# Will this change to a Trainium2 kernel pass its check?

The kernel runs 3 model parts in a row (ditl, santa, persimmon) on the 8 cores of one Trainium2 chip. It is written with Tile and Bass and kept as a source tree under src/, which a build step joins into one file. The check builds it, runs it in the instruction-level simulator with the race detector on, and compares the outputs with a reference. The source before the change passes.

## The change

~~~diff
--- a/src/common/norm.py
+++ b/src/common/norm.py
@@ -1,7 +1,7 @@
 from src.common.types import ADD, BF16, MUL, POW, SUB
 def stats(nc, s, x, work, i):
     return s.dve.up(nc.vector.bn_stats(out=work[:, 6 * i : 6 * i + 6], in_=x))
-def normalise(nc, s, out, x, work, groups, eps, minus_half, rows=slice(0, 128), between=None):
+def normalise(nc, s, out, x, work, groups, eps, minus_half, rows=slice(0, 128)):
     w, at = work[rows], 6 * groups
     nc.vector.wait_ge(s.dve.sem, s.dve.n)
     n = s.dve.up(nc.vector.bn_aggr(out=w[:, at : at + 2], in_=w[:, :at]))
@@ -10,8 +10,6 @@
     nc.gpsimd.wait_ge(s.dve.sem, n)
     r = w[:, at + 3 : at + 4]
     n = s.pool.up(nc.gpsimd.tensor_tensor(out=r, in0=w[:, at + 2 : at + 3], in1=minus_half[rows], op=POW))
-    if between:
-        between()
     nc.vector.wait_ge(s.pool.sem, n)
     return [s.dve.up(nc.vector.tensor_scalar(out=out[:, i * 512 : (i + 1) * 512], in0=part, scalar1=w[:, at : at + 1], scalar2=r, op0=SUB, op1=MUL))
             for i, part in enumerate(x)]
--- a/src/ditl/attention.py
+++ b/src/ditl/attention.py
@@ -2,7 +2,7 @@
 from src.common.section import section
 from src.common.types import BF16, MUL
 from src.ditl import config as cfg
-from src.ditl import qkv
+from src.ditl import mod, qkv
 def unit(env, m, g, h):
     nc, c, index = env.nc, env.consts, 2 * g + h
     lo, free = 64 * h, 64 - 64 * h
@@ -50,7 +50,12 @@
 def run(env, m):
     c = env.consts
     with section(env, "a_attention") as s:
-        Pipeline(env, s, cfg.SCALE).run([unit(env, m, g, h) for g in range(2) for h in range(2)], lambda: qkv.last(env, m, s))
+        ps, late = env.arena.bank(7), []
+        early = {
+            (0, 2): lambda: late.append(mod.partial(env, m, s, 1, ps[:, 264:296], ps[:, 296:424])) or next(late[0]),
+            (0, 4): lambda: next(late[0], None),
+        }
+        Pipeline(env, s, cfg.SCALE).run([unit(env, m, g, h) for g in range(2) for h in range(2)], lambda: qkv.last(env, m, s), early)
         s.free(s.pe, m.q, m.k, m.v, m.pt, m.mw, m.mixq, c.ident, *env.arena.banks(*range(8)))
         s.free(s.dve, m.q, m.mw, m.rec, m.mixq, c.blocks, *env.arena.banks(*range(8)))
         s.free(s.act, m.pt, *env.arena.banks(*range(8)))
--- a/src/ditl/layer.py
+++ b/src/ditl/layer.py
@@ -19,7 +19,6 @@
     for name in ("b_mod", "b_up"):
         pack.load(nc.sync, name, env.ins["ditl_" + name])
     bias.load(nc.sync, m.brow, [env.ins[name][:] for name in ("ditl_b_o", "ditl_b_down")])
-    weights.mod(env, 1)
     return pack
 def attention_half(env):
     nc, tc = env.nc, env.tc
@@ -39,17 +38,17 @@
         qkv.fold(env, m, 1)
         pack.turn(nc, env.arena.bank(7), c.ident)
         pack.out(nc, m.bmod[:], "b_mod", "b_up")
-        mod.compute(env, m, 1, 0)
-        exchange.gather(cc, 3, m.z1[:], m.part1[:], "R i f -> S R (i f)")
-        warm.up(env, 5, 7, 1)
+        warm.up(env, 8, 7)
         qkv.first(env, m)
         consts.build_sums(env)
         qkv.second(env, m)
         env.stream.hold()
+        weights.mod(env, 1)
         weights.out(env)
         weights.up(env, range(0, 8))
         mod.load_gates(env, m)
         attention.run(env, m)
+        exchange.gather(cc, 3, m.z1[:], m.part1[:], "R i f -> S R (i f)")
         for g, mix in enumerate((m.mix0, m.mix1)):
             exchange.scatter(cc, 4, m.mixes[:, :, g, :], mix[:], "R p (S i) -> S p R i", wait=g == 1, acquire=m.mixes[:])
         mod.columns(env, m, 1)
--- a/src/ditl/ln.py
+++ b/src/ditl/ln.py
@@ -8,17 +8,17 @@
     with section(env, "a_ln1") as s:
         for i in range(2):
             norm.stats(nc, s, m.x[:, i * 512 : (i + 1) * 512], m.work, i)
-        part = mod.partial(env, m, s, 0)
-        ready = norm.normalise(nc, s, m.xn[:], norm.chunks(m.x), m.work, 2, cfg.EPS, c.minus_half, between=lambda: next(part))[-1]
-        next(part, None)
+        ready = norm.normalise(nc, s, m.xn[:], norm.chunks(m.x), m.work, 2, cfg.EPS, c.minus_half)[-1]
+        for _ in mod.partial(env, m, s, 0, a.bank(0), a.bank(1)[:, 0:128]):
+            pass
         one, two = norm.turn(nc, s, norm.places(env, 2, 8), [m.xn[:, k:1024:8] for k in range(8)], c.ident[:], [ready] * 2)
         for i, (eng, up, n, lo, hi, copy) in enumerate(((nc.vector, s.dve, one, 0, 5, nc.vector.tensor_copy), (nc.scalar, s.act, two, 5, 8, nc.scalar.copy))):
             eng.wait_ge(s.pe.sem, n)
             src = a.bank(2 + i).bitcast(BF16)[:, 0 : (hi - lo) * 128].rearrange("p (k g i) -> p g k i", k=hi - lo, g=2)
             up.up(copy(m.xt[:, :, lo:hi, :], src))
-        s.free(s.dve, m.x, m.xn, m.work, m.xt, c.minus_half, *a.banks(2))
+        s.free(s.dve, m.x, m.xn, m.work, m.xt, c.minus_half, *a.banks(0, 2))
         s.free(s.act, m.xt, *a.banks(2))
-        s.free(s.pe, c.ident, m.xn, *a.banks(2))
+        s.free(s.pe, c.ident, m.xn, *a.banks(0, 2))
         s.free(s.pool, m.work, c.minus_half)
 def second(env, m, s):
     nc, c = env.nc, env.consts
--- a/src/ditl/mod.py
+++ b/src/ditl/mod.py
@@ -16,23 +16,19 @@
     nc.vector.tensor_tensor(out=m.srow[:], in0=m.th[:], in1=m.cond[:], op=MUL)
     nc.tensor.matmul(ps, m.srow[:], c.ones[0:1, 0:1], start=True, stop=True)
     nc.vector.tensor_copy(m.sc[:], ps)
-def partial(env, m, s, part):
+def partial(env, m, s, part, ps, t):
     nc, c, n, w = env.nc, env.consts, TILES[part], env.stream.get(f"a_mod{part}")
-    ps, t, rows = env.arena.bank(0), env.arena.bank(1), (m.part0, m.part1)[part]
+    rows = (m.part0, m.part1)[part]
     for i in range(n):
         last = nc.tensor.matmul(ps[:, i : i + 1], w[:, i * 128 : (i + 1) * 128], m.sc[:], start=True, stop=True)
     nc.vector.wait_ge(s.pe.sem, s.pe.up(last))
     nc.tensor.wait_ge(s.dve.sem, s.dve.up(nc.vector.tensor_copy(m.own[:, 0:n], ps[:, 0:n])))
-    k = s.pe.up(nc.tensor.transpose(t[0:n, 0:128], m.own[:, 0:n], c.ident32[:]))
-    s.free(s.pe, w, m.sc, m.own, c.ident32, *env.arena.banks(0))
+    k = s.pe.up(nc.tensor.transpose(t[0:n], m.own[:, 0:n], c.ident32[:]))
+    s.free(s.pe, w, m.sc, m.own, c.ident32)
     yield
     nc.vector.wait_ge(s.pe.sem, k)
-    s.dve.up(nc.vector.tensor_copy(rows[:], t[0:n, 0:128]))
-    s.free(s.dve, m.own, rows, *env.arena.banks(0))
-def compute(env, m, part, which):
-    with section(env, f"a_mod{part}", which) as s:
-        for _ in partial(env, m, s, part):
-            pass
+    s.dve.up(nc.vector.tensor_copy(rows[:], t[0:n]))
+    s.free(s.dve, m.own, rows)
 def first_columns(env, m, s, ps):
     nc, c = env.nc, env.consts
     for h in range(2):
--- a/src/ditl/pipeline.py
+++ b/src/ditl/pipeline.py
@@ -38,7 +38,7 @@
             nc.vector.wait_ge(s.pe.sem, s.pe.up(last))
             unit.norm(s, self.out(k))
             self.late = (unit, self.out(k), s.dve.n) if unit.after else None
-    def run(self, units, early):
+    def run(self, units, early, steps):
         nc, s = self.nc, self.s
         for step in range(8):
             self.score(units, 0, step)
@@ -63,6 +63,8 @@
                 if before:
                     self.weigh(units, *before)
                 before = (k, j, self.freed[b])
+                if (k, j) in steps:
+                    steps[k, j]()
                 if j == 2 and self.late:
                     late, bank, count = self.late
                     late.after(s, bank, count)
--- a/src/ditl/weights.py
+++ b/src/ditl/weights.py
@@ -1,7 +1,7 @@
 from src.common.weights import tiled
 def mod(env, part):
     cols = (slice(0, 2048), slice(2048, 6144))[part]
-    env.stream.load(f"a_mod{part}", [128, cols.stop - cols.start], lambda t: [(t[:], env.ins["ditl_w_mod"][:, cols])], slot=part)
+    env.stream.load(f"a_mod{part}", [128, cols.stop - cols.start], lambda t: [(t[:], env.ins["ditl_w_mod"][:, cols])], slot=(0, 6)[part])
 def rows(env, name, slots, js=None):
     for j in js if js is not None else range(len(slots)):
         env.stream.load(f"a_{name}{j}", [128, 4, 1024], lambda t, j=j: [(t[:], tiled(env.ins[f"ditl_w_{name}"], 4 * j, 4))], slot=slots[j])
~~~

## Review

The diff moves weights.mod(env, 1) behind the stream hold and changes its slot from 1 to 6, and moves part 1 of mod.partial into attention. This look asks which lines of src/ load, get, hold or place stream tiles and by which slot numbers.

~~~text
$ grep -rnE 'stream\.|slot|weights\.[a-z]+\(' src
src/ditl/layer.py:14:    weights.mod(env, 0)
src/ditl/layer.py:15:    weights.qkv(env)
src/ditl/layer.py:22:    weights.mod(env, 1)
src/ditl/layer.py:48:        env.stream.hold()
src/ditl/layer.py:49:        weights.out(env)
src/ditl/layer.py:50:        weights.up(env, range(0, 8))
src/ditl/layer.py:64:    env.stream.hold()
src/ditl/layer.py:65:    santa_weights.projections(env)
src/ditl/layer.py:66:    weights.down(env, range(0, 2))
src/ditl/layer.py:69:    weights.down(env, range(2, 8))
src/ditl/layer.py:71:def finish(env, cc, slot):
src/ditl/layer.py:73:    exchange.to_core_0(env, cc, slot, [env.y0_all[r] for r in range(8)], m.y[:], env.y0_all[:, :, :])
src/ditl/mod.py:20:    nc, c, n, w = env.nc, env.consts, TILES[part], env.stream.get(f"a_mod{part}")
src/ditl/weights.py:4:    env.stream.load(f"a_mod{part}", [128, cols.stop - cols.start], lambda t: [(t[:], env.ins["ditl_w_mod"][:, cols])], slot=part)
src/ditl/weights.py:5:def rows(env, name, slots, js=None):
src/ditl/weights.py:6:    for j in js if js is not None else range(len(slots)):
src/ditl/weights.py:7:        env.stream.load(f"a_{name}{j}", [128, 4, 1024], lambda t, j=j: [(t[:], tiled(env.ins[f"ditl_w_{name}"], 4 * j, 4))], slot=slots[j])
src/ditl/weights.py:9:    env.stream.load("a_qkv", [128, 3, 8, 128], lambda t: [(t[:, i], env.ins[f"ditl_w_{n}"].rearrange("(p k) c -> p k c", k=8)) for i, n in enumerate("qkv")], slot=2)
src/ditl/weights.py:15:        env.stream.load(f"a_up{j}", [128, 8, 512], lambda t, part=part: [(t[:], tiled(env.ins["ditl_w_up"], 0, 8, part))], slot=(10, 11, 0, 1, 2, 3, 4, 5)[j])
src/ditl/ffn.py:11:            ps, w = a.bank(4 + j % 4), env.stream.get(f"a_up{j}")
src/ditl/ffn.py:32:            w = env.stream.get(f"a_down{k // 4}")
src/ditl/qkv.py:15:    nc, a, c, w = env.nc, env.arena, env.consts, env.stream.get("a_qkv")
src/ditl/qkv.py:51:                self.env.stream.go(nc.tensor)
src/ditl/out.py:15:    ws = [env.stream.get(f"a_o{j}") for j in range(2)]
src/ditl/out.py:24:                env.stream.go(nc.tensor)
src/common/stream.py:9:        self.sems = [env.tc.alloc_semaphore(f"slot{i}") for i in range(SLOTS + 3)]
src/common/stream.py:23:    def load(self, name, shape, srcs, slot):
src/common/stream.py:24:        at = RING + slot * SLOT if slot < SLOTS else CACHE + (slot - SLOTS) * SLOT
src/common/stream.py:26:        parts, done, sem = srcs(t), {}, self.sems[slot]
src/common/exchange.py:7:def _land(cc, slot, inc, wait, acquire, sources=()):
src/common/exchange.py:8:    key = (id(cc), slot)
src/common/exchange.py:11:        cc.wait_inc(cc.sems[slot], Due.total.pop(key), acquire=[acquire], acquire_for_writing=list(sources))
src/common/exchange.py:12:def gather(cc, slot, dst, src, pattern, wait=True, acquire=None):
src/common/exchange.py:13:    inc = cc.remote_dma_broadcast_einops(dst, src, remote_sem=cc.sems[slot], repeat=pattern)
src/common/exchange.py:14:    _land(cc, slot, inc, wait, dst if acquire is None else acquire)
src/common/exchange.py:15:def scatter(cc, slot, dst, src, pattern, wait=True, acquire=None, **sizes):
src/common/exchange.py:16:    inc = cc.remote_dma_broadcast_einops(dst, src, remote_sem=cc.sems[slot], rearrange=pattern, sizes=sizes or None)
src/common/exchange.py:17:    _land(cc, slot, inc, wait, dst if acquire is None else acquire)
src/common/exchange.py:18:def to_core_0(env, cc, slot, dst, src, whole):
src/common/exchange.py:23:        cc.remote_dma(dst[rank], src, remote_sem=cc.sems[slot], pid=to.peer_pid, routing_id=to.peer_routing_id, dma_engine_mask=to.peer_dma_mask)
(104 lines in all)
~~~

The grep showed, in the lines it printed: stream.load in src/ditl/weights.py takes a slot, src/common/stream.py line 24 places it at RING + slot * SLOT if slot < SLOTS, and qkv.py line 51 and out.py line 24 call stream.go. This look reads stream.py: what does hold delay?

~~~text
$ cat -n src/common/stream.py | sed -n '1,60p'
1	from src.common.types import BF16, KB
2	SLOT = 8 * KB
3	SLOTS = 12
4	RING = 104 * KB
5	CACHE = 80 * KB
6	class Stream:
7	    def __init__(self, env):
8	        self.env, self.loads = env, {}
9	        self.sems = [env.tc.alloc_semaphore(f"slot{i}") for i in range(SLOTS + 3)]
10	        self.gate, self.held, self.opened, self.passed = env.tc.alloc_semaphore("gate"), 0, 0, 0
11	        self.paused = env.tc.alloc_semaphore("paused")
12	    def hold(self):
13	        self.held += 1
14	    def pause(self):
15	        self.held += 1
16	        self.passed = self.held
17	        with self.env.tc.tile_critical(name="pause", done={(self.paused, 1): []}):
18	            self.env.nc.sync.wait_ge(self.gate, self.held)
19	            self.env.nc.sync.nop().then_inc(self.paused, 1)
20	    def go(self, engine):
21	        self.opened += 1
22	        engine.nop().then_inc(self.gate, 1)
23	    def load(self, name, shape, srcs, slot):
24	        at = RING + slot * SLOT if slot < SLOTS else CACHE + (slot - SLOTS) * SLOT
25	        t = self.env.arena.place(f"w_{name}", shape, BF16, at)
26	        parts, done, sem = srcs(t), {}, self.sems[slot]
27	        with self.env.tc.tile_critical(name=f"load_{name}", done=done):
28	            if self.passed < self.held:
29	                self.passed = self.held
30	                self.env.nc.sync.wait_ge(self.gate, self.held)
31	            for view, src in parts:
32	                self.env.nc.sync.dma_start(out=view, in_=src).then_inc(sem, 16)
33	            done[(sem, 16 * len(parts))] = [t[:]]
34	        self.loads[name] = t
35	        return t
36	    def get(self, name):
37	        return self.loads[name]
~~~

The first grep also showed src/ditl/weights.py with the slot numbers of qkv (2) and up (10, 11, 0 to 5), while the slots of out and down were not shown in full. This look asks which slot numbers out and down use, so that slot 6 can be compared with its neighbours.

~~~text
$ cat -n src/ditl/weights.py | sed -n '1,25p'
1	from src.common.weights import tiled
2	def mod(env, part):
3	    cols = (slice(0, 2048), slice(2048, 6144))[part]
4	    env.stream.load(f"a_mod{part}", [128, cols.stop - cols.start], lambda t: [(t[:], env.ins["ditl_w_mod"][:, cols])], slot=part)
5	def rows(env, name, slots, js=None):
6	    for j in js if js is not None else range(len(slots)):
7	        env.stream.load(f"a_{name}{j}", [128, 4, 1024], lambda t, j=j: [(t[:], tiled(env.ins[f"ditl_w_{name}"], 4 * j, 4))], slot=slots[j])
8	def qkv(env):
9	    env.stream.load("a_qkv", [128, 3, 8, 128], lambda t: [(t[:, i], env.ins[f"ditl_w_{n}"].rearrange("(p k) c -> p k c", k=8)) for i, n in enumerate("qkv")], slot=2)
10	def out(env):
11	    rows(env, "o", (8, 9))
12	def up(env, js):
13	    for j in js:
14	        part = (512 * j, 512 * j + 512)
15	        env.stream.load(f"a_up{j}", [128, 8, 512], lambda t, part=part: [(t[:], tiled(env.ins["ditl_w_up"], 0, 8, part))], slot=(10, 11, 0, 1, 2, 3, 4, 5)[j])
16	def down(env, js):
17	    rows(env, "down", (6, 7, 10, 11, 0, 1, 2, 3), js)
~~~

stream.py lines 28 to 30 make the first load after a hold wait on sync for the gate; weights.py lines 11 and 17 give o slots 8 and 9 and down slot 6 first. With a_mod1 now behind that gate, this look asks where qkv.py line 51 calls go on the tensor engine.

~~~text
$ cat -n src/ditl/qkv.py | sed -n '1,75p'
1	from src.common.section import section
2	from src.common.types import ACT, ADD, MUL
3	from src.ditl import mod
4	Q, K, V = range(3)
5	def load(env, m):
6	    for i, n in enumerate("qkv"):
7	        env.nc.sync.dma_start(out=m.b3[:, i, :], in_=env.ins[f"ditl_b_{n}"][:].unsqueeze(0))
8	def prepare(env, m):
9	    nc = env.nc
10	    for h, lo in ((0, 64), (1, 0)):
11	        nc.vector.memset(m.q[lo : lo + 64, h], 0.0)
12	        nc.vector.memset(m.k[lo : lo + 64, h], 1.0)
13	    nc.vector.memset(m.mw[:], 0.0)
14	def fold(env, m, which):
15	    nc, a, c, w = env.nc, env.arena, env.consts, env.stream.get("a_qkv")
16	    with section(env, "a_fold", which) as s:
17	        ps = a.bank(6)
18	        mod.first_columns(env, m, s, ps)
19	        ready = s.dve.n
20	        nc.scalar.wait_ge(s.dve.sem, ready)
21	        for k in range(8):
22	            scale = m.cols[:, k : k + 1]
23	            if k < 5:
24	                nc.vector.wait_ge(s.dve.sem, ready)
25	                s.dve.up(nc.vector.tensor_scalar(out=m.wf[:, :, k, :], in0=w[:, :, k, :], scalar1=scale, scalar2=None, op0=MUL))
26	            else:
27	                s.act.up(nc.scalar.activation(m.wf[:, :, k, :], w[:, :, k, :], ACT.Copy, scale=scale))
28	        nc.tensor.wait_ge(s.dve.sem, ready)
29	        for i in (Q, K):
30	            col = ps[:, 16 + i : 17 + i]
31	            for k in range(8):
32	                nc.tensor.matmul(col, w[:, i, k, :], m.sh[:, k : k + 1], start=k == 0, stop=False)
33	            nc.tensor.matmul(col, m.b3[0:1, i, :], c.ones[0:1, 0:1], start=False, stop=True)
34	        row = ps[0:1, 128:256]
35	        for k in range(8):
36	            nc.tensor.matmul(row, m.sh[:, k : k + 1], w[:, V, k, :], start=k == 0, stop=False)
37	        nc.vector.wait_ge(s.pe.sem, s.pe.up(nc.tensor.matmul(row, c.ones[0:1, 0:1], m.b3[0:1, V, :], start=False, stop=True)))
38	        s.dve.up(nc.vector.tensor_copy(m.qkb[:], ps[:, 16:18]))
39	        s.dve.up(nc.vector.tensor_copy(m.vrow[:], row))
40	        s.free(s.pe, w, m.z0, m.sh, m.b3, c.ones, *a.banks(6))
41	        s.free(s.dve, w, m.sh, m.cols, m.bm1, m.wf, m.qkb, m.vrow, *a.banks(6))
42	        s.free(s.act, w, m.cols, m.wf)
43	class Half:
44	    def __init__(self, env, m, s, g):
45	        self.env, self.m, self.s, self.g, self.nc, self.xs = env, m, s, g, env.nc, (m.xs0, m.xs1)[g]
46	    def turned(self, i, b, engines, go=False):
47	        nc, m, s, ps = self.nc, self.m, self.s, self.env.arena.bank(b)
48	        for k in range(8):
49	            last = nc.tensor.matmul(ps, m.wf[:, i, k, :], self.xs[:, :, k, :], start=k == 0, stop=k == 7)
50	            if go and k == 0:
51	                self.env.stream.go(nc.tensor)
52	        n = s.pe.up(last)
53	        for h, eng in enumerate(engines):
54	            rows = slice(64 * h, 64 * h + 64)
55	            out, src, bias = (m.q, m.k)[i][rows, h, self.g].rearrange("p r i -> p (r i)"), ps[rows], m.qkb[rows, i : i + 1]
56	            eng.wait_ge(s.pe.sem, n)
57	            if eng is nc.vector:
58	                s.dve.up(nc.vector.tensor_scalar_add(out, src, bias))
59	            else:
60	                s.act.up(nc.scalar.activation(out, src, ACT.Identity, bias=bias))
61	    def values(self, b):
62	        nc, m, s, c, ps = self.nc, self.m, self.s, self.env.consts, self.env.arena.bank(b)
63	        nc.tensor.matmul(ps.rearrange("p (j f) -> p j f", j=4), c.ones[0:1, :], m.vrow[:].unsqueeze(1).broadcast_to([1, 4, 128]), start=True, stop=False, skip_group_check=True)
64	        for j in range(4):
65	            for k in range(8):
66	                for r in range(2):
67	                    last = nc.tensor.matmul(ps[64 * r : 64 * r + 64, 128 * j : 128 * j + 128], self.xs[:, 2 * j + r, k, :], m.wf[:, V, k, :], start=False, stop=k == 7, skip_group_check=True)
68	        nc.scalar.wait_ge(s.pe.sem, s.pe.up(last))
69	        s.act.up(nc.scalar.copy(m.v[:, 4 * self.g : 4 * self.g + 4, :, 0:64], ps.rearrange("p (j h f) -> p j h f", j=4, h=2)))
70	def free(env, m, s, xs, banks, *turned):
71	    s.free(s.pe, m.wf, xs, m.vrow, env.consts.ones, *env.arena.banks(*banks))
72	    s.free(s.dve, m.qkb, *turned, *env.arena.banks(*banks))
73	    s.free(s.act, m.qkb, m.v, *turned, *env.arena.banks(*banks))
74	def first(env, m):
75	    nc = env.nc
~~~

qkv.py line 51 puts go on the tensor engine inside turned when go is set; the caller that sets it was not in those lines. This look reads on in qkv.py: which half or last passes go=True, and which banks do first, second and last take and free?

~~~text
$ cat -n src/ditl/qkv.py | sed -n '74,110p'
74	def first(env, m):
75	    nc = env.nc
76	    with section(env, "a_qkv0", 0) as s:
77	        half = Half(env, m, s, 0)
78	        half.turned(K, 0, (nc.vector, nc.scalar))
79	        half.turned(Q, 1, (nc.vector, nc.scalar))
80	        half.values(4)
81	        free(env, m, s, m.xs0, (0, 4), m.q, m.k)
82	def second(env, m):
83	    nc = env.nc
84	    with section(env, "a_qkv1", 1) as s:
85	        half = Half(env, m, s, 1)
86	        half.turned(K, 5, (nc.vector, nc.scalar), go=True)
87	        half.values(6)
88	        free(env, m, s, m.xs1, (5, 6), m.k)
89	def last(env, m, s):
90	    half = Half(env, m, s, 1)
91	    half.turned(Q, 7, (env.nc.scalar, env.nc.scalar))
92	    s.free(s.pe, m.wf, m.xs1)
93	    s.free(s.act, m.qkb)
~~~

Lines 86 and 89 to 93 show go inside second, so before the attention section; last writes bank 7 by matmul and reads it on scalar. The diff puts partial in bank 7 columns 264 to 424. This look asks when pipeline.py calls last, fires the steps (0,2) and (0,4), and writes bank 7.

~~~text
$ cat -n src/ditl/pipeline.py | sed -n '1,78p'
1	from src.common.types import ACT, AX, BF16, MAX
2	TURNED = slice(448, 512)
3	class Unit:
4	    def __init__(self, scores, maxima, turn, shift, keys, weigh, norm, after=None):
5	        self.scores, self.maxima, self.turn, self.shift = scores, maxima, turn, shift
6	        self.keys, self.weigh, self.norm, self.after = keys, weigh, norm, after
7	class Pipeline:
8	    def __init__(self, env, s, scale):
9	        self.env, self.nc, self.s, self.scale = env, env.nc, s, scale
10	        self.read, self.freed = [0, 0], [0, 0]
11	        self.tiles = self.copied = 0
12	        self.late = None
13	    def out(self, k):
14	        return self.env.arena.bank(6 + k % 2)
15	    def score(self, units, k, step):
16	        if k >= len(units):
17	            return
18	        nc, s, unit, i = self.nc, self.s, units[k], step // 2
19	        pair = self.env.arena.bank(2 * (i % 2), 2)
20	        if step % 2 == 0:
21	            nc.tensor.wait_ge(s.dve.sem, self.read[i % 2])
22	        last = unit.scores[i](pair, step % 2)
23	        if step % 2:
24	            nc.vector.wait_ge(s.pe.sem, s.pe.up(last))
25	            src, dst = unit.maxima[i](pair)
26	            self.read[i % 2] = self.maxed = s.dve.up(nc.vector.tensor_reduce(out=dst, in_=src, axis=AX, op=MAX, negate=True))
27	    def turn(self, unit, k):
28	        nc, s, t = self.nc, self.s, self.out(k)[:, TURNED].bitcast(BF16)
29	        nc.tensor.wait_ge(s.dve.sem, self.maxed)
30	        nc.tensor.wait_ge(s.act.sem, self.copied)
31	        nc.vector.wait_ge(s.pe.sem, s.pe.up(unit.turn(t)))
32	        self.ready = s.dve.up(unit.shift(t))
33	    def weigh(self, units, k, j, n):
34	        nc, s, unit = self.nc, self.s, units[k]
35	        nc.tensor.wait_ge(s.act.sem, n)
36	        last = unit.weigh(j, self.out(k))
37	        if j == 7:
38	            nc.vector.wait_ge(s.pe.sem, s.pe.up(last))
39	            unit.norm(s, self.out(k))
40	            self.late = (unit, self.out(k), s.dve.n) if unit.after else None
41	    def run(self, units, early):
42	        nc, s = self.nc, self.s
43	        for step in range(8):
44	            self.score(units, 0, step)
45	            if step == 3:
46	                early()
47	        self.turn(units[0], 0)
48	        for step in range(2):
49	            self.score(units, 1, step)
50	        before = None
51	        for k, unit in enumerate(units):
52	            nc.tensor.wait_ge(s.dve.sem, self.ready)
53	            for j in range(8):
54	                b = self.tiles % 2
55	                self.tiles += 1
56	                nc.tensor.wait_ge(s.act.sem, self.freed[b])
57	                last, src, dst = unit.keys[j](self.env.arena.bank(4 + b))
58	                nc.scalar.wait_ge(s.pe.sem, s.pe.up(last))
59	                self.freed[b] = s.act.up(nc.scalar.activation(dst, src, ACT.Exp, scale=self.scale))
60	                if j == 7 and k + 1 < len(units):
61	                    self.turn(units[k + 1], k + 1)
62	                self.score(units, k + 1 + (j > 5), (j + 2) % 8)
63	                if before:
64	                    self.weigh(units, *before)
65	                before = (k, j, self.freed[b])
66	                if j == 2 and self.late:
67	                    late, bank, count = self.late
68	                    late.after(s, bank, count)
69	                    self.late, self.copied = None, s.act.n
70	        self.weigh(units, *before)
71	        late, bank, count = self.late
72	        late.after(s, bank, count)
~~~

pipeline.py lines 46, 56, 59 and 61: last runs at step 3; at (0,2) tensor has awaited the exp of (0,0), behind the scalar reads of bank 7; unit 1 turns into bank 7 at (0,7). Open: slot 6 memory (152 KB to 160 KB), and the life of part1, own, sc, ident32. Which tiles are placed where?

~~~text
$ grep -rnE 'place\(|KB|\b(own|sc|part1|ident32|z1)\b.*(=|\[)|"(own|sc|part1|part0|ident32|z1|pt|th)"' src/ditl
src/ditl/layer.py:28:    landing = [m.z0[:], m.z1[:], m.xs0[:], m.xs1[:], m.mixes[:]]
src/ditl/layer.py:43:        exchange.gather(cc, 3, m.z1[:], m.part1[:], "R i f -> S R (i f)")
src/ditl/plan.py:1:from src.common.types import BF16, F32, KB
src/ditl/plan.py:2:A = 4 * KB
src/ditl/plan.py:5:    "x1": ([128, 1024], F32, A + 2 * KB),
src/ditl/plan.py:6:    "xn": ([128, 1024], BF16, A + 6 * KB),
src/ditl/plan.py:7:    "work": ([128, 64], F32, A + 8 * KB),
src/ditl/plan.py:8:    "own": ([128, 32], F32, A + 8 * KB + 256),
src/ditl/plan.py:9:    "cond": ([1, 128], BF16, A + 40 * KB),
src/ditl/plan.py:10:    "th": ([1, 128], F32, A + 41 * KB),
src/ditl/plan.py:11:    "srow": ([1, 128], BF16, A + 42 * KB),
src/ditl/plan.py:12:    "sc": ([128, 1], BF16, A + 8 * KB + 448),
src/ditl/plan.py:13:    "cols": ([128, 48], F32, A + 8 * KB + 480),
src/ditl/plan.py:14:    "bmod": ([128, 80], F32, A + 8 * KB + 672),
src/ditl/plan.py:15:    "rows": ([80, 128], BF16, A + 9 * KB + 32),
src/ditl/plan.py:16:    "part0": ([16, 128], BF16, A + 9 * KB + 288),
src/ditl/plan.py:17:    "part1": ([32, 128], BF16, A + 9 * KB + 544),
src/ditl/plan.py:18:    "y": ([128, 1024], BF16, A + 10 * KB),
src/ditl/plan.py:19:    "pt": ([128, 2, 8, 512], BF16, A + 12 * KB),
src/ditl/plan.py:20:    "xs0": ([128, 8, 8, 64], BF16, A + 12 * KB),
src/ditl/plan.py:21:    "xs1": ([128, 8, 8, 64], BF16, A + 20 * KB),
src/ditl/plan.py:22:    "hid": ([128, 32, 128], BF16, A + 28 * KB),
src/ditl/plan.py:23:    "wf": ([128, 3, 8, 128], BF16, A + 28 * KB),
src/ditl/plan.py:24:    "xt": ([128, 2, 8, 64], BF16, A + 34 * KB),
src/ditl/plan.py:25:    "sh": ([128, 8], BF16, A + 36 * KB),
src/ditl/plan.py:26:    "bm1": ([128, 2, 8], BF16, A + 36 * KB + 32),
src/ditl/plan.py:27:    "qkb": ([128, 2], F32, A + 36 * KB + 64),
src/ditl/plan.py:28:    "b3": ([1, 3, 128], BF16, A + 36 * KB + 128),
src/ditl/plan.py:29:    "vrow": ([1, 128], BF16, A + 36 * KB + 896),
src/ditl/plan.py:30:    "brow": ([128, 1024], BF16, A + 76 * KB),
src/ditl/plan.py:31:    "q": ([128, 2, 2, 8, 64], BF16, A + 44 * KB),
src/ditl/plan.py:32:    "k": ([128, 2, 2, 8, 64], BF16, A + 48 * KB),
src/ditl/plan.py:33:    "v": ([128, 8, 2, 65], BF16, A + 52 * KB),
src/ditl/plan.py:34:    "mw": ([128, 4, 128], BF16, A + 54 * KB + 256),
src/ditl/plan.py:35:    "mixq": ([128, 8, 128], BF16, A + 55 * KB + 256),
src/ditl/plan.py:36:    "rec": ([128, 4, 4], F32, A + 57 * KB + 256),
src/ditl/plan.py:37:    "mix0": ([128, 512], BF16, A + 58 * KB),
src/ditl/plan.py:38:    "mix1": ([128, 512], BF16, A + 59 * KB),
src/ditl/plan.py:39:    "mixes": ([128, 8, 2, 64], BF16, A + 60 * KB),
src/ditl/plan.py:40:    "h2": ([128, 8, 128], BF16, A + 62 * KB),
(52 lines in all)
~~~

plan.py lines 8, 12, 17 and 19: own, sc and part1 end below A + 10 KB, clear of pt at A + 12 KB. ident32 and the tiles at 152 KB were not shown. This look asks where ident32 lives, what build_sums builds, and which other tiles are placed in the ring area.

~~~text
$ grep -rnE 'ident32|\.place\(|def build_sums|def place|\.get\(f?"|stream\.load\(|\(6, 7|z1|part1' src
src/ditl/layer.py:28:    landing = [m.z0[:], m.z1[:], m.xs0[:], m.xs1[:], m.mixes[:]]
src/ditl/layer.py:43:        exchange.gather(cc, 3, m.z1[:], m.part1[:], "R i f -> S R (i f)")
src/ditl/plan.py:17:    "part1": ([32, 128], BF16, A + 9 * KB + 544),
src/ditl/plan.py:45:    "z1": ([8, 4096], BF16, A + 88 * KB),
src/ditl/mod.py:20:    nc, c, n, w = env.nc, env.consts, TILES[part], env.stream.get(f"a_mod{part}")
src/ditl/mod.py:21:    ps, t, rows = env.arena.bank(0), env.arena.bank(1), (m.part0, m.part1)[part]
src/ditl/mod.py:26:    k = s.pe.up(nc.tensor.transpose(t[0:n, 0:128], m.own[:, 0:n], c.ident32[:]))
src/ditl/mod.py:27:    s.free(s.pe, w, m.sc, m.own, c.ident32, *env.arena.banks(0))
src/ditl/mod.py:45:    nc, c, n, z = env.nc, env.consts, TILES[1], m.z1
src/ditl/mod.py:63:            nc.tensor.matmul(bank, c.ones[0:8, :], m.z1[:, cols], start=True, stop=False)
src/ditl/mod.py:67:        s.free(s.pe, m.z1, m.bgate, c.ones, *a.banks(4, 5))
src/ditl/weights.py:4:    env.stream.load(f"a_mod{part}", [128, cols.stop - cols.start], lambda t: [(t[:], env.ins["ditl_w_mod"][:, cols])], slot=part)
src/ditl/weights.py:7:        env.stream.load(f"a_{name}{j}", [128, 4, 1024], lambda t, j=j: [(t[:], tiled(env.ins[f"ditl_w_{name}"], 4 * j, 4))], slot=slots[j])
src/ditl/weights.py:9:    env.stream.load("a_qkv", [128, 3, 8, 128], lambda t: [(t[:, i], env.ins[f"ditl_w_{n}"].rearrange("(p k) c -> p k c", k=8)) for i, n in enumerate("qkv")], slot=2)
src/ditl/weights.py:15:        env.stream.load(f"a_up{j}", [128, 8, 512], lambda t, part=part: [(t[:], tiled(env.ins["ditl_w_up"], 0, 8, part))], slot=(10, 11, 0, 1, 2, 3, 4, 5)[j])
src/ditl/weights.py:17:    rows(env, "down", (6, 7, 10, 11, 0, 1, 2, 3), js)
src/ditl/ffn.py:11:            ps, w = a.bank(4 + j % 4), env.stream.get(f"a_up{j}")
src/ditl/ffn.py:32:            w = env.stream.get(f"a_down{k // 4}")
src/ditl/qkv.py:15:    nc, a, c, w = env.nc, env.arena, env.consts, env.stream.get("a_qkv")
src/ditl/out.py:15:    ws = [env.stream.get(f"a_o{j}") for j in range(2)]
src/common/norm.py:20:def places(env, first, n):
src/common/arena.py:12:    def place(self, name, shape, dtype, at):
src/common/arena.py:21:            setattr(out, name, self.place(f"{layer}_{name}", shape, dtype, at))
src/common/stream.py:25:        t = self.env.arena.place(f"w_{name}", shape, BF16, at)
src/common/consts.py:9:    "ident32": ([P, P], F32, 2048),
src/common/consts.py:27:    pick(out=c.ident32[:], in_=c.ones32[:], pattern=[[-1, P]], compare_op=eq, fill=0.0, base=0, channel_multiplier=1)
src/common/consts.py:46:def build_sums(env):
src/common/consts.py:49:    add(c.sixteen[:], c.ident32[:].rearrange("p (r i) -> p i r", i=16))
src/common/consts.py:52:    add(c.eight[:], c.ident32[:].rearrange("p (r i) -> p r i", i=16))
src/common/consts.py:56:    add(c.pairs[:], c.ident32[0:48, 0:48].rearrange("p (g b) -> p g b", b=2))
src/common/consts.py:57:    add(c.parity[:], c.ident32[0:48, 0:48].rearrange("p (g b) -> p b g", b=2))
src/santa/layer.py:68:    landing = [m.h2s0[:], m.z0[:], m.z1[:], m.z2[:], m.z3[:], env.y1[1][0:2]]
src/santa/layer.py:87:    with tc.collective(replica_groups=ALL, shared_outs=[c.hs[:], c.xr[:], env.y1[1][2:4], m.z0[:], m.z1[:]], sems=6) as cc:
src/santa/plan.py:41:    "part1": ([128, 3, 512], BF16, A + 23 * KB),
src/santa/fold.py:14:    nc, wkv, wq = env.nc, env.stream.get("b_kv"), env.stream.get("b_q")
src/santa/fold.py:28:    nc, wkv, wq, ps = env.nc, env.stream.get("b_kv"), env.stream.get("b_q"), env.arena.bank(6)
src/santa/weights.py:8:        env.stream.load(f"b_o{j}", [128, 2, 2048], lambda t, j=j: [(t[:], tiled(env.ins["santa_w_o"], 2 * j, 2))], slot=4 + j)
src/santa/weights.py:11:        env.stream.load(f"b_up{j}", [128, 4, 1024], lambda t, j=j: [(t[:], tiled(env.ins["santa_w_up"], 4 * j, 4))], slot=j)
src/santa/weights.py:14:        env.stream.load(f"b_down{j}", [128, 2, 2048], lambda t, j=j: [(t[:], tiled(env.ins["santa_w_down"], 2 * j, 2))], slot=4 + j)
src/santa/ffn.py:7:    ws = [env.stream.get(f"b_up{j}") for j in range(4)]
(56 lines in all)
~~~

consts.py line 9 puts ident32 at byte 2048 and build_sums reads it; plan.py line 45 puts z1 at A + 88 KB. Open from the diff: warm.up lost its argument 1 and mod.compute its section 0, and first and second pass 0 and 1. What does section.py do with that argument, and how does free count?

~~~text
$ cat -n src/common/section.py | sed -n '1,60p'
1	from contextlib import contextmanager
2	ENGINES = ("pe", "act", "dve", "pool", "sp")
3	class Count:
4	    def __init__(self, sem):
5	        self.sem, self.n = sem, 0
6	    def up(self, inst, by=1):
7	        inst.then_inc(self.sem, by)
8	        self.n += by
9	        return self.n
10	class Section:
11	    def __init__(self, sems, done):
12	        self.done = done
13	        for name, sem in zip(ENGINES, sems):
14	            setattr(self, name, Count(sem))
15	    def free(self, count, *tensors, at=None):
16	        self.done.setdefault((count.sem, count.n if at is None else at), []).extend(t[:] for t in tensors)
17	@contextmanager
18	def section(env, name, which=0):
19	    done = {}
20	    s = Section(env.sems[which], done)
21	    with env.tc.tile_critical(name=name, done=done):
22	        yield s
23	        for e in ENGINES:
24	            c = getattr(s, e)
25	            if c.n:
26	                done.setdefault((c.sem, c.n), [])
~~~

section.py line 20 picks env.sems[which], shared by sections of the same number, and line 16 frees at the count of the moment. Without compute (0) and with warm.up changed, sections with the same semaphores may now be neighbours. This look asks what stands around warm.up, the gather and hold in layer.py.

~~~text
$ cat -n src/ditl/layer.py | sed -n '8,72p'
8	    runs = tokens.own_rows(env.ins["ditl_x"], env.pid)
9	    for i, eng in ((2, nc.scalar), (0, nc.sync), (1, nc.scalar), (3, nc.sync)):
10	        p, n, rows = runs[i]
11	        eng.dma_start(out=m.x[p : p + n, :], in_=rows)
12	        if i == 2:
13	            mod.load(env, m)
14	    weights.mod(env, 0)
15	    weights.qkv(env)
16	    mod.load_first(env, m)
17	    qkv.load(env, m)
18	    pack = columns.Pack(m.rows)
19	    for name in ("b_mod", "b_up"):
20	        pack.load(nc.sync, name, env.ins["ditl_" + name])
21	    bias.load(nc.sync, m.brow, [env.ins[name][:] for name in ("ditl_b_o", "ditl_b_down")])
22	    weights.mod(env, 1)
23	    return pack
24	def attention_half(env):
25	    nc, tc = env.nc, env.tc
26	    m = env.ditl = env.arena.table("a", plan.TABLE)
27	    nc.vector.memset(m.v[:], 1.0)
28	    landing = [m.z0[:], m.z1[:], m.xs0[:], m.xs1[:], m.mixes[:]]
29	    with tc.collective(replica_groups=ALL, shared_outs=landing, sems=5) as cc:
30	        pack = start(env)
31	        c = consts.build(env)
32	        mod.silu(env, m)
33	        ln.first(env, m)
34	        exchange.gather(cc, 0, m.z0[:], m.part0[:], "R i f -> S R (i f)")
35	        for g, xs in enumerate((m.xs0, m.xs1)):
36	            exchange.gather(cc, 1 + g, xs[:], m.xt[:, g], "R p k i -> S p R k i")
37	        consts.build_rest(env)
38	        qkv.prepare(env, m)
39	        qkv.fold(env, m, 1)
40	        pack.turn(nc, env.arena.bank(7), c.ident)
41	        pack.out(nc, m.bmod[:], "b_mod", "b_up")
42	        mod.compute(env, m, 1, 0)
43	        exchange.gather(cc, 3, m.z1[:], m.part1[:], "R i f -> S R (i f)")
44	        warm.up(env, 5, 7, 1)
45	        qkv.first(env, m)
46	        consts.build_sums(env)
47	        qkv.second(env, m)
48	        env.stream.hold()
49	        weights.out(env)
50	        weights.up(env, range(0, 8))
51	        mod.load_gates(env, m)
52	        attention.run(env, m)
53	        for g, mix in enumerate((m.mix0, m.mix1)):
54	            exchange.scatter(cc, 4, m.mixes[:, :, g, :], mix[:], "R p (S i) -> S p R i", wait=g == 1, acquire=m.mixes[:])
55	        mod.columns(env, m, 1)
56	        mod.gate(env, m, 0, 0)
57	        warm.up(env, 8, 7)
58	def feed_forward_half(env, load_next):
59	    m = env.ditl
60	    out.run(env, m)
61	    mod.gate(env, m, 1, 0)
62	    warm.up(env, 5, 7)
63	    out.norm_second(env, m)
64	    env.stream.hold()
65	    santa_weights.projections(env)
66	    weights.down(env, range(0, 2))
67	    load_next(env)
68	    ffn.up(env, m)
69	    weights.down(env, range(2, 8))
70	    ffn.down(env, m)
71	def finish(env, cc, slot):
72	    m = env.ditl
~~~

layer.py lines 39 to 52 show fold 1, compute 0, warm 1, first and second before attention; go at line 47 precedes the gated load, so that gate opens. Slot 6 next goes to down at line 66. With compute gone, which number does warm.up take by default, and do neighbouring sections elsewhere share one?

~~~text
$ grep -rnE 'section\(env|sections?\(|def up\(env|def turn\(|env\.sems|self\.sems|\.bank\(7\)|def banks|which' src
src/ditl/layer.py:40:        pack.turn(nc, env.arena.bank(7), c.ident)
src/ditl/mod.py:32:def compute(env, m, part, which):
src/ditl/mod.py:33:    with section(env, f"a_mod{part}", which) as s:
src/ditl/mod.py:44:def columns(env, m, which):
src/ditl/mod.py:47:    with section(env, "a_columns1", which) as s:
src/ditl/mod.py:57:def gate(env, m, g, which):
src/ditl/mod.py:60:    with section(env, f"a_gate{g}", which) as s:
src/ditl/ln.py:8:    with section(env, "a_ln1") as s:
src/ditl/attention.py:23:    def turn(t):
src/ditl/attention.py:52:    with section(env, "a_attention") as s:
src/ditl/weights.py:12:def up(env, js):
src/ditl/ffn.py:6:def up(env, m):
src/ditl/ffn.py:8:    with section(env, "a_up") as s:
src/ditl/ffn.py:28:    with section(env, "a_down", 1) as s:
src/ditl/qkv.py:14:def fold(env, m, which):
src/ditl/qkv.py:16:    with section(env, "a_fold", which) as s:
src/ditl/qkv.py:76:    with section(env, "a_qkv0", 0) as s:
src/ditl/qkv.py:84:    with section(env, "a_qkv1", 1) as s:
src/ditl/out.py:16:    with section(env, "a_out", 1) as s:
src/ditl/out.py:31:    with section(env, "a_ln2", 1) as s:
src/ditl/pipeline.py:27:    def turn(self, unit, k):
src/common/norm.py:22:def turn(nc, s, banks, cols, ident, ready):
src/common/warm.py:5:def up(env, n, bank, which=0):
src/common/warm.py:7:    with section(env, "warm", which) as s:
src/common/section.py:18:def section(env, name, which=0):
src/common/section.py:20:    s = Section(env.sems[which], done)
src/common/arena.py:25:    def banks(self, *which):
src/common/arena.py:26:        return list({id(self.psum[i]): self.psum[i] for i in which}.values())
src/common/stream.py:9:        self.sems = [env.tc.alloc_semaphore(f"slot{i}") for i in range(SLOTS + 3)]
src/common/stream.py:26:        parts, done, sem = srcs(t), {}, self.sems[slot]
src/common/columns.py:10:    def turn(self, nc, bank, ident):
src/common/env.py:6:        self.sems = [[tc.alloc_semaphore(f"{e}{i}") for e in ENGINES] for i in range(2)]
src/santa/layer.py:56:def add_up(env, cc, slot, g, nb, which):
src/santa/layer.py:58:    y = ffn.add_up(env, m, g, nb, which, env.persimmon.work if g else None)
src/santa/fold.py:15:    with section(env, "b_fold", 1) as s:
src/santa/fold.py:29:    with section(env, "b_bias", 0) as s:
src/santa/ln.py:9:    with section(env, "b_ln1") as s:
src/santa/attention.py:25:    def turn(self, i):
src/santa/attention.py:59:    with section(env, "b_attention") as s:
src/santa/weights.py:9:def up(env, js):
(60 lines in all)
~~~

warm.py line 5 shows which=0 by default; layer.py line 56 (gate, 0) then line 57 (warm, 0) already neighbour on one set. How Tile handles the shared set between them is not shown. Do other callers pass between, compute or run's arguments, and which tiles lie at or above A + 63 KB?

~~~text
$ grep -rnE 'between|normalise\(|Pipeline\(|compute\(|partial\(|TILES =|"[a-z0-9]+": .*A( \+ (6[3-9]|[789][0-9]|1[0-9][0-9]) \* KB)?\),|range\(n\)|banks\(bank|bank\(bank|^(A|RING|CACHE) =' src
src/ditl/layer.py:42:        mod.compute(env, m, 1, 0)
src/ditl/plan.py:2:A = 4 * KB
src/ditl/plan.py:4:    "x": ([128, 1024], BF16, A),
src/ditl/plan.py:30:    "brow": ([128, 1024], BF16, A + 76 * KB),
src/ditl/plan.py:41:    "gate0": ([128, 1024], F32, A + 68 * KB),
src/ditl/plan.py:42:    "gate1": ([128, 1024], F32, A + 72 * KB),
src/ditl/plan.py:43:    "tmp": ([128, 1024], F32, A + 80 * KB),
src/ditl/plan.py:44:    "z0": ([8, 2048], BF16, A + 84 * KB),
src/ditl/plan.py:45:    "z1": ([8, 4096], BF16, A + 88 * KB),
src/ditl/plan.py:46:    "bgate": ([1, 2, 1024], BF16, A + 96 * KB),
src/ditl/mod.py:4:TILES = (16, 32)
src/ditl/mod.py:19:def partial(env, m, s, part):
src/ditl/mod.py:22:    for i in range(n):
src/ditl/mod.py:32:def compute(env, m, part, which):
src/ditl/mod.py:34:        for _ in partial(env, m, s, part):
src/ditl/mod.py:48:        for i in range(n):
src/ditl/ln.py:11:        part = mod.partial(env, m, s, 0)
src/ditl/ln.py:12:        ready = norm.normalise(nc, s, m.xn[:], norm.chunks(m.x), m.work, 2, cfg.EPS, c.minus_half, between=lambda: next(part))[-1]
src/ditl/ln.py:25:    ready = norm.normalise(nc, s, m.xn[:], norm.chunks(m.x1), m.work, 2, cfg.EPS, c.minus_half)
src/ditl/attention.py:53:        Pipeline(env, s, cfg.SCALE).run([unit(env, m, g, h) for g in range(2) for h in range(2)], lambda: qkv.last(env, m, s))
src/common/norm.py:4:def normalise(nc, s, out, x, work, groups, eps, minus_half, rows=slice(0, 128), between=None):
src/common/norm.py:13:    if between:
src/common/norm.py:14:        between()
src/common/norm.py:21:    return [(env.arena.bank(first + 2 * (k // 8) + (k % 8 > 4)).bitcast(BF16)[:, at * 128 : (at + 1) * 128]) for k in range(n) for at in ((k % 8) % 5,)]
src/common/warm.py:4:    return env.nc.tensor.matmul(env.arena.bank(bank), c.ones[:], c.blocks[:].rearrange("p b f -> p (b f)"), start=True, stop=True)
src/common/warm.py:8:        for _ in range(n):
src/common/warm.py:11:        s.free(s.pe, c.ones, c.blocks, *env.arena.banks(bank))
src/common/stream.py:4:RING = 104 * KB
src/common/stream.py:5:CACHE = 80 * KB
src/santa/plan.py:2:A = 4 * KB
src/santa/plan.py:9:    "rows": ([44, 128], BF16, A + 96 * KB),
src/santa/plan.py:13:    "brow": ([128, 1024], BF16, A),
src/santa/plan.py:31:    "mix0": ([128, 2, 384], BF16, A + 64 * KB),
src/santa/plan.py:42:    "part2": ([128, 3, 512], BF16, A),
src/santa/ln.py:12:        ready = norm.normalise(nc, s, m.xn[:], norm.chunks(x), m.work, 2, cfg.EPS, c.minus_half)[-1]
src/santa/ln.py:26:    ready = norm.normalise(nc, s, m.xn2[:], norm.chunks(m.x1), m.work, 4, cfg.EPS, c.minus_half)
src/persimmon/plan.py:2:A = 4 * KB
src/persimmon/plan.py:8:    "t": ([128, 768], F32, A),
src/persimmon/plan.py:9:    "qkv": ([48, 2, 4, 64], F32, A),
src/persimmon/plan.py:20:    "ys": ([48, 8, 256], BF16, A),
(41 lines in all)
~~~

The last result shows the only normalise call passing between is ln.py line 12, which the diff rewrites; compute has one caller and Pipeline one construction. bgate at A + 96 KB is [1, 2, 1024] BF16, ending at 104 KB where the ring begins. The shown lines leave open how Tile handles a shared semaphore set. The question: does the changed kernel pass?

## Verdict

1. The change loads a_mod1 after the hold into slot 6, computes its partial inside attention in bank 7, and gathers z1 afterwards.
2. Gate: stream.py line 30 makes the a_mod1 load wait. qkv.py lines 51 and 86 open the gate in second, emitted before attention (layer.py lines 47 to 52), so no cycle appears.
3. Memory: slot 6 starts at 104 + 6 * 8 = 152 KB; 4096 BF16 columns fill 8 KB. up and out avoid slot 6; a_down0 takes it later. own, sc and part1 end below A + 10 KB, clear of pt at A + 12 KB. ident32 is still read by build_sums and is not rebuilt.
4. Bank 7: last is read by scalar at step 3. At (0,2) tensor awaits freed[0], the exp of (0,0), which scalar issues later than those reads. Unit 1 first writes bank 7 at (0,7), after the vector copy at (0,4); turn waits for maxed from (0,5), later on vector than that copy.
5. Frees: part1 is freed at the count of its copy; attention frees all banks at its end. In ln.py the added bank 0 covers what partial freed before.
6. Weightiest risk: warm and first now neighbour on set 0. gate and warm (layer.py lines 56 and 57) already do so in the passing source. Tile's handling of a shared set was not read, so this stays open, but likely holds.

Forecast: passes.

## The check

~~~text
tile_stack_ditl_santa_persimmon.py: 50 modules, 1801 lines
Relative error of output 0 in the simulator: 2.409e-03
Relative error of output 1 in the simulator: 4.772e-03
Relative error of output 2 in the simulator: 5.071e-03
1 passed
~~~

## What the pass rests on

The check printed 1 passed with three relative errors, without saying what ordered the scalar reads of bank 7 before the matmuls of partial. The step (0,2) stands behind the exp waits in pipeline.py lines 35 and 56. This look asks whether attention.py holds another tensor wait on scalar before (0,0).

~~~text
$ cat -n src/ditl/attention.py | sed -n '1,65p'
1	from src.ditl.pipeline import Pipeline, Unit
2	from src.common.section import section
3	from src.common.types import BF16, MUL
4	from src.ditl import config as cfg
5	from src.ditl import mod, qkv
6	def unit(env, m, g, h):
7	    nc, c, index = env.nc, env.consts, 2 * g + h
8	    lo, free = 64 * h, 64 - 64 * h
9	    queries = m.q[:, h, g].rearrange("p r i -> p (r i)")
10	    keys = m.k[:, h].rearrange("p g r i -> p (g r i)")
11	    def score(i):
12	        def f(pair, b):
13	            q = queries[:, i * 128 : (i + 1) * 128]
14	            return nc.tensor.matmul(pair[:, b, :], q, keys[:, b * 512 : (b + 1) * 512], start=True, stop=True)
15	        return f
16	    def maxima(i):
17	        return lambda pair: (pair.rearrange("p b f -> p (b f)"), m.mw[:, index, free + i : free + i + 1])
18	    def key(j):
19	        def f(bank):
20	            last = nc.tensor.matmul(bank, keys[:, j * 128 : (j + 1) * 128], queries, start=True, stop=True)
21	            return last, bank, m.pt[:, index % 2, j, :]
22	        return f
23	    def turn(t):
24	        return nc.tensor.transpose(t, m.mw[:, index, :], c.ident[:])
25	    def shift(t):
26	        out = queries[free : free + 64].rearrange("p (b f) -> p b f", b=4)
27	        src = t[free : free + 64].unsqueeze(1).broadcast_to([64, 4, 128])
28	        return nc.vector.tensor_tensor(out=out, in0=src, in1=c.blocks[free : free + 64], op=MUL)
29	    def weigh(j, bank):
30	        for i in range(4):
31	            last = nc.tensor.matmul(bank[:, 65 * i : 65 * i + 65], m.pt[:, index % 2, j, i * 128 : (i + 1) * 128], m.v[:, j, h, :],
32	                                    start=j == 0 and i == 0, stop=j == 7, skip_group_check=True)
33	        return last
34	    def norm(s, bank):
35	        out = bank[:, 0:260].rearrange("p (t f) -> p t f", t=4)
36	        rec = m.rec[:, index, :]
37	        n = s.dve.up(nc.vector.reciprocal(rec, out[:, :, 64]))
38	        nc.vector.wait_ge(s.dve.sem, n)
39	        s.dve.up(nc.vector.tensor_tensor(out=m.mixq[:, 4 * g : 4 * g + 4, lo : lo + 64], in0=out[:, :, 0:64],
40	                                         in1=rec.unsqueeze(2).broadcast_to([128, 4, 64]), op=MUL))
41	    def after(s, bank, n):
42	        t, mix = bank.bitcast(BF16)[:, 0:512], (m.mix0, m.mix1)[g]
43	        nc.tensor.wait_ge(s.dve.sem, n)
44	        for i in range(4):
45	            last = nc.tensor.transpose(t[:, i * 128 : (i + 1) * 128], m.mixq[:, 4 * g + i, :], c.ident[:])
46	        nc.scalar.wait_ge(s.pe.sem, s.pe.up(last))
47	        s.act.up(nc.scalar.copy(mix[:], t))
48	        s.free(s.act, mix)
49	    return Unit([score(i) for i in range(4)], [maxima(i) for i in range(4)], turn, shift, [key(j) for j in range(8)], weigh, norm, after if h else None)
50	def run(env, m):
51	    c = env.consts
52	    with section(env, "a_attention") as s:
53	        ps, late = env.arena.bank(7), []
54	        early = {
55	            (0, 2): lambda: late.append(mod.partial(env, m, s, 1, ps[:, 264:296], ps[:, 296:424])) or next(late[0]),
56	            (0, 4): lambda: next(late[0], None),
57	        }
58	        Pipeline(env, s, cfg.SCALE).run([unit(env, m, g, h) for g in range(2) for h in range(2)], lambda: qkv.last(env, m, s), early)
59	        s.free(s.pe, m.q, m.k, m.v, m.pt, m.mw, m.mixq, c.ident, *env.arena.banks(*range(8)))
60	        s.free(s.dve, m.q, m.mw, m.rec, m.mixq, c.blocks, *env.arena.banks(*range(8)))
61	        s.free(s.act, m.pt, *env.arena.banks(*range(8)))
~~~

attention.py holds no tensor wait on scalar before (0,0). Lines 29 to 32 set start once per unit, on the first columns at j == 0, and then accumulate, so a start from partial in a bank under accumulation may matter; bank 7 is idle there. What do the docs say a start covers?

~~~text
$ grep -rnE 'zero region|zero_region|pending.?zero|skip_group_check|has_written|start=True|accumulation group' docs
(library or docs, not printed)
~~~

The simulator and the build may treat what a start covers differently from the pages. This look asks which lines of lib/concourse name a region that a matmul start clears.

~~~text
$ grep -rnE 'zero.?region|pending.?zero|skip_group_check|accumulation group|has_written' lib/concourse
(library or docs, not printed)
~~~

In docs/trainium-docs/memories/02-psum.md, lines 14 and 105 to 135 say that a start clears the written bits of the whole 2 KiB bank on the quadrants written, and lines 166 to 173 describe the simulator. Does a skipped check open a group there?

~~~text
$ cat -n docs/trainium-docs/memories/02-psum.md | sed -n '154,174p'
(library or docs, not printed)
~~~

02-psum.md lines 169 and 173: in the simulator a matmul with skip_group_check=True opens no group, and with the check skipped a start that clears another group's bits leads to wrong numbers without an error message. Bank 7 holds no open sum at (0,2). It must also be past its scalar reads, which hangs on the step (0,2). This run asks whether step (0,0), ahead of every exp wait, leaves those reads unordered.

The safety rests on the step (0,2). qkv.last writes bank 7, and scalar reads it at step 3. By (0,2) tensor has waited for the exp of (0,0) (pipeline.py lines 35 and 56), issued on scalar after those reads, so partial may write columns 264 to 424. At (0,0) line 56 awaits a count of 0, copied is still 0, nothing is weighed yet, and the other tensor waits in pipeline.py up to there are on vector. The matmuls of partial then overwrite bank 7 with no order against the scalar reads: a data race.

~~~diff
--- a/src/ditl/attention.py
+++ b/src/ditl/attention.py
@@ -52,7 +52,7 @@
     with section(env, "a_attention") as s:
         ps, late = env.arena.bank(7), []
         early = {
-            (0, 2): lambda: late.append(mod.partial(env, m, s, 1, ps[:, 264:296], ps[:, 296:424])) or next(late[0]),
+            (0, 0): lambda: late.append(mod.partial(env, m, s, 1, ps[:, 264:296], ps[:, 296:424])) or next(late[0]),
             (0, 4): lambda: next(late[0], None),
         }
         Pipeline(env, s, cfg.SCALE).run([unit(env, m, g, h) for g in range(2) for h in range(2)], lambda: qkv.last(env, m, s), early)
~~~

The build should succeed, and the race detector should stop the run with a RaceCondition on PSUM bank 7, between a tensor matmul from src/ditl/mod.py and a scalar activation from src/ditl/qkv.py that reads bank 7.

~~~text
tile_stack_ditl_santa_persimmon.py: 50 modules, 1801 lines
E   concourse.bass_interp.WorkerRaceCondition: Worker process crashed during simulation: 1 (exit code 1), 2 (exit code 1), 3 (exit code 1), 4 (exit code 1), 5 (exit code 1), 6 (exit code 1), 7 (exit code 1), 8 (exit code 1)
E   Worker 1 raised bass_rust.PsumBankConflict: PSUM bank conflict (core 0): PE WRITE(bank7) and the earlier Activation READ(bank7) both use PSUM bank 7, partitions 0-31, and nothing orders them: the earlier instruction is Activation instruction #14 and engine PE is only synchronized with Activation instructions through #13. Two engines may not access one 2048-byte PSUM bank within the same 32-partition quadrant at the same time, reads included and whether or not their bytes overlap (here partitions 0-63 on Activation and 0-127 on PE): the bank is one single-ported RAM per partition and the hardware does not arbitrate. On trn2 the NEFF runs to completion and NRT reports TRAINIUM_NC_ERROR_TYPE_PSUM_COLLISION (NRT_EXEC_COMPLETED_WITH_ERR, code 1004), a colliding read can return corrupted data and a colliding Activation or DVE write is mostly dropped; measured for every pairing of a PE write, an Activation read or write and a DVE read or write in one block, clean across quadrants and across banks. Order the two with a semaphore wait, or put them on different banks. (neuron-cc's schedule
E   Prior Instruction I-635 : ACT Activation wait:S[DVE_88]>=10 out=[dt.bfloat16@timed_kernel/a_q_127_set+512:[[2048, 64], [1, 512]]] in=[dt.float32@bank7_set:[[512, 64], [1, 512]], dt.float32@timed_kernel/a_qkb_123_set:[[2, 64], [1, 1]], 1, 0] func=ActivationFunctionType.Identity  update:S[act0]++1 layer=timed_kernel
E   Current Instruction I-665 :  PE Matmult wait:S[slot6]>=16 out=[dt.float32@bank7_set+264:[[512, 128], [1, 1]]] in=[dt.bfloat16@timed_kernel/a_sc_108_set:[[1, 128], [1, 1]], dt.bfloat16@timed_kernel/w_a_mod1_556_set:[[4096, 128], [1, 128]]] start_tensor_calc=True stop_tensor_calc=True tile_size=(128, 128) tile_position=(0, 0)  layer=timed_kernel
E   Prior READ AP: PhysicalAccessPattern(ap=[[512, 64], [1, 512]], offset=0, dtype=dt.float32, dynamic_ap_info=None, memref='bank7', memsetref='bank7_set', shape_register=None, bass_ap=None)
E   Current WRITE AP: PhysicalAccessPattern(ap=[[512, 128], [1, 1]], offset=264, dtype=dt.float32, dynamic_ap_info=None, memref='bank7', memsetref='bank7_set', shape_register=None, bass_ap=None)
E   Prior Instruction Traceback:
E     File "test_sim_stack_ditl_santa_persimmon.py", line 1161, in test_tile_stack_ditl_santa_persimmon
E       _rtest()
E     File "test_sim_stack_ditl_santa_persimmon.py", line 867, in test_tile_stack_ditl_santa_persimmon
E       _ret = tile_stack_ditl_santa_persimmon_kernel(tc, ins, outs)
E     File "src/main.py:24, in tile_stack_ditl_santa_persimmon_kernel
E       schedule__run(env)
E     File "src/schedule.py:5, in schedule__run
E       ditl_layer__attention_half(env)
E     File "src/ditl/layer.py:50, in ditl_layer__attention_half
E       ditl_attention__run(env, m)
E     File "src/ditl/attention.py:58, in ditl_attention__run
E       ditl_pipeline__Pipeline(env, s, ditl_config__SCALE).run([ditl_attention__unit(env, m, g, h) for g in range(2) for h in range(2)], lambda: ditl_qkv__last(env, m, s), early)
E     File "src/ditl/pipeline.py:46, in run
E       early()
E     File "src/ditl/attention.py:58, in <lambda>
E       ditl_pipeline__Pipeline(env, s, ditl_config__SCALE).run([ditl_attention__unit(env, m, g, h) for g in range(2) for h in range(2)], lambda: ditl_qkv__last(env, m, s), early)
E     File "src/ditl/qkv.py:91, in ditl_qkv__last
E       half.turned(ditl_qkv__Q, 7, (env.nc.scalar, env.nc.scalar))
E     File "src/ditl/qkv.py:60, in turned
E       s.act.up(nc.scalar.activation(out, src, common_types__ACT.Identity, bias=bias))
E   Current Instruction Traceback:
E     File "test_sim_stack_ditl_santa_persimmon.py", line 1161, in test_tile_stack_ditl_santa_persimmon
E       _rtest()
E     File "test_sim_stack_ditl_santa_persimmon.py", line 867, in test_tile_stack_ditl_santa_persimmon
E       _ret = tile_stack_ditl_santa_persimmon_kernel(tc, ins, outs)
E     File "src/main.py:24, in tile_stack_ditl_santa_persimmon_kernel
E       schedule__run(env)
E     File "src/schedule.py:5, in schedule__run
E       ditl_layer__attention_half(env)
E     File "src/ditl/layer.py:50, in ditl_layer__attention_half
E       ditl_attention__run(env, m)
E     File "src/ditl/attention.py:58, in ditl_attention__run
E       ditl_pipeline__Pipeline(env, s, ditl_config__SCALE).run([ditl_attention__unit(env, m, g, h) for g in range(2) for h in range(2)], lambda: ditl_qkv__last(env, m, s), early)
...
E       (0, 0): lambda: late.append(ditl_mod__partial(env, m, s, 1, ps[:, 264:296], ps[:, 296:424])) or next(late[0]),
E     File "src/ditl/mod.py:23, in ditl_mod__partial
E       last = nc.tensor.matmul(ps[:, i : i + 1], w[:, i * 128 : (i + 1) * 128], m.sc[:], start=True, stop=True)
E   (The other workers' errors are in this exception's `raised`, and on stderr.)
1 failed
~~~

## Why

In src/ditl/attention.py, partial is emitted at step (0,2) and writes columns 264 to 424 of PSUM bank 7. Scalar reads that bank earlier, for qkv.last (qkv.py line 60). By (0,2) tensor has waited for the exp of (0,0), issued on scalar after those reads (pipeline.py lines 35 and 56), and the check passed. With only the step moved to (0,0), the matmul at mod.py line 23 was stopped with PsumBankConflict: the read was Activation instruction #14, and tensor was synchronized only through #13. The runs do not isolate which of the two waits suffices.

In these runs, tensor writes that reused bank 7 after the scalar reads of qkv.last held behind a wait for a later exp on scalar, and failed ahead of such a wait.

Read before the verdict: src/common/stream.py:1-60, src/ditl/weights.py:1-25, src/ditl/qkv.py:1-75, src/ditl/qkv.py:74-110, src/ditl/pipeline.py:1-78, src/common/section.py:1-60, src/ditl/layer.py:8-72.
